# Will this change to a Trainium2 kernel pass its check?

The kernel runs 4 model parts in a row (deberta, fastc, griffin, zamba) on the 8 cores of one Trainium2 chip. It is written with Tile and Bass and kept as a source tree under src/, which a build step joins into one file. The check builds it, runs it in the instruction-level simulator with the race detector on, and compares the outputs with a reference. The source before the change passes.

## The change

~~~diff
--- a/src/common/consts.py
+++ b/src/common/consts.py
@@ -2,7 +2,7 @@
 from src.common.kit import ALU, BF, F32
 EPS = (1e-5, 1e-6)
 def spans(first, last):
-    return [Span("ident", 256, first, last), Span("ident32", 512, first, last), Span("ones", 256, first, last), Span("neghalf", 4, first, last), Span("ones8", 512, first, last), Span("tick", 64, first, last, copies=2), Span("pick", 4 * 104 * 2, first, last)] + [Span(f"eps{e}", 4, first, last) for e in EPS]
+    return [Span("ident", 256, first, last), Span("ident32", 512, first, last), Span("ones", 256, first, last), Span("neghalf", 4, first, last), Span("spare", 4, first, last), Span("ones8", 512, first, last), Span("tick", 64, first, last, copies=2), Span("pick", 4 * 104 * 2, first, last)] + [Span(f"eps{e}", 4, first, last) for e in EPS]
 def diagonal(nc, tile, base=0):
     nc.gpsimd.memset(tile, 1.0)
     nc.gpsimd.affine_select(out=tile, in_=tile, pattern=[[-1, tile.shape[-1]]], compare_op=ALU.is_equal, fill=0.0, base=base, channel_multiplier=1)
--- a/src/common/exchange.py
+++ b/src/common/exchange.py
@@ -15,24 +15,23 @@
     def __init__(self, buf, place, src=None):
         self.buf, self.place, self.src = buf, place, src
 class Window:
-    def __init__(self, kit, dsts, root=None, stream=None):
+    def __init__(self, kit, dsts, root=None):
         self.kit, self.dsts, self.root = kit, dsts, root
-        outs = dsts + ([root.buf] if root else [])
-        self.block = kit.tc.collective(replica_groups=GROUPS, shared_outs=outs, sems=len(outs), stream=stream)
+        outs = [*dsts.values()] + ([root.buf] if root else [])
+        self.block = kit.tc.collective(replica_groups=GROUPS, shared_outs=outs, sems=len(outs))
         self.cc = self.block.__enter__()
-    def post(self, i, src, **pattern):
-        cc, dst = self.cc, self.dsts[i]
-        inc = cc.remote_dma_broadcast_einops(dst, src, remote_sem=cc.sems[i], **pattern)
-        cc.wait_inc(cc.sems[i], inc, acquire=[dst])
-        return self
+        self.sems = dict(zip([*dsts, "root"], self.cc.sems))
+    def post(self, name, src, **pattern):
+        cc, dst, sem = self.cc, self.dsts[name], self.sems[name]
+        inc = cc.remote_dma_broadcast_einops(dst, src, remote_sem=sem, **pattern)
+        cc.wait_inc(sem, inc, acquire=[dst])
     def deliver(self, src):
-        cc, root, sem = self.cc, self.root, self.cc.sems[len(self.dsts)]
+        cc, root, sem = self.cc, self.root, self.sems["root"]
         for arm in self.kit.tc.SwitchCoreId([mybir.EngineType.Pool]):
             rank, pa, mask = route_to_root(arm)
             cc.remote_dma(root.place(rank), src, remote_sem=sem, pid=pa.pnc, routing_id=pa.rid, dma_engine_mask=mask)
             if rank == 0:
                 cc.wait_inc(sem, CORES * ROOT_ENGINES, acquire=[root.buf])
-        return self
     def close(self):
         self.block.__exit__(None, None, None)
 
--- a/src/common/kit.py
+++ b/src/common/kit.py
@@ -20,15 +20,17 @@
         return tile
     def ps(self, bank, shape, dtype=F32):
         return self.arena.ps(bank, shape, dtype)
+    def table(self, func):
+        self.nc.scalar.activation(out=self.sb("spare", [128, 1], F32)[:], in_=self["neghalf"][:], func=func)
     def later(self, *jobs):
         self.jobs += jobs
     def idle(self, count):
         for _ in range(min(count, len(self.jobs))):
             self.jobs.pop(0)()
-    def open(self, *dsts, root=None, stream=None):
+    def open(self, root=None, **dsts):
         if self.window:
             self.window.close()
-        self.window = Window(self, list(dsts), root, stream)
+        self.window = Window(self, dsts, root)
     def __getitem__(self, name):
         return self.t[name]
 
--- a/src/deberta/attention.py
+++ b/src/deberta/attention.py
@@ -8,7 +8,7 @@
     mx, out = Banks(k, [7]), k.sb("d_mix", [128, 2, 2, Q])
     jobs = qkv.rest(k, 6)
     k.nc.vector.memset(out[64:128, 1], 0.0)
-    k.open(k.sb("d_mixr", [128, 2, 8, OWN])[:])
+    k.open(mix=k.sb("d_mixr", [128, 2, 8, OWN])[:])
     sums = {}
     def mix(h, pT):
         at = 64 * (h % 2)
@@ -27,7 +27,7 @@
     turned = [k.sb("sm_pT", [128, softmax.KT, Q], BF) for _ in range(2)]
     units = [unit(h, qt, turned[h % 2]) for h in range(HPC) for qt in range(PER_HEAD)]
     softmax.run(k, units, Banks(k, [0, 2], 2), Banks(k, [4, 5]), jobs, 2)
-    k.window.post(0, out[:].rearrange("p h u q -> p h (u q)"), rearrange="R p h (S t) -> S p h R t")
+    k.window.post("mix", out[:].rearrange("p h u q -> p h (u q)"), rearrange="R p h (S t) -> S p h R t")
     k.stream.advance("d.out", k["d_mixr"][0:1, 0, 0, 0:16])
     warm.keep(k, 3, 20)
 
--- a/src/fastc/attention.py
+++ b/src/fastc/attention.py
@@ -3,10 +3,9 @@
 from src.common.kit import ALU, BF, F32
 from src.fastc.config import EDGE, OWN, WIN
 HALF = 384
-def run(k, root):
+def run(k):
     nc, mx = k.nc, Banks(k, [6, 7])
     out = k.sb("f_mix", [64, 8, WIN])
-    k.open(k.sb("f_mixr", [64, 8, WIN])[:], root=root)
     def mix(half, pT):
         ps = mx.take([128, HALF], F32)
         softmax.mix(k, ps[:64], lambda kt: k["f_va"][:, kt, :], pT)
@@ -23,7 +22,7 @@
     for dst, src in (((slice(1, 8), left), (slice(0, 7), slice(OWN - EDGE, OWN))), ((0, left), (7, slice(OWN - EDGE, OWN))),
                      ((slice(0, 7), right), (slice(1, 8), slice(0, EDGE))), ((7, right), (0, slice(0, EDGE)))):
         nc.gpsimd.tensor_copy(out=out[(slice(None), *dst)], in_=out[(slice(None), *src)])
-    k.window.post(0, out[:].rearrange("p s t -> p (s t)"), rearrange="R p (S t) -> S p R t")
+    k.window.post("mix", out[:].rearrange("p s t -> p (s t)"), rearrange="R p (S t) -> S p R t")
     k.stream.advance("f.out", k["f_mixr"][0:1, 0, 0:16])
     k.window.deliver(k["y0"][:])
     warm.keep(k, 3, 8)
--- a/src/fastc/plan.py
+++ b/src/fastc/plan.py
@@ -16,7 +16,7 @@
         s("f_sign", 8, "d.out", "d.mlp"), s("f_mask", 40, "d.out", "f.conv"), s("f_side", 8, "d.out", "f.conv"),
         s("f_perm", WIN * 2, "d.out", "f.conv"), s("f_diag", TAPS * KD * 256, "d.end", "f.conv"),
         s("f_rot", 384 * 4, "f.qkv", copies=4), s("f_qT", TOKENS * 2, "f.qkv", "f.attn"), s("f_kT", TOKENS * 2, "f.qkv", "f.attn"),
-        s("f_va", 6 * HD * 2, "f.qkv", "f.attn"), s("f_mix", 8 * WIN * 2, "f.attn", "f.out"), s("f_mixr", 8 * WIN * 2, "f.attn", "f.out"),
+        s("f_va", 6 * HD * 2, "f.qkv", "f.attn"), s("f_mix", 8 * WIN * 2, "f.attn", "f.out"), s("f_mixr", 8 * WIN * 2, "f.ffn1", "f.out"),
         s("f_x2", D * 4, "f.out", "f.ffn2"), s("f_sig", KD * WIN * 4, "f.conv"), s("f_uT", KD * WIN * 2, "f.conv"),
         s("f_sT", KD * OWN * 2, "f.conv"), s("f_cv", D * 4, "f.conv"), s("f_x3", D * 4, "f.conv", "f.end"),
         s("f_x4", D * 4, "f.end"), s("f_n5", D * 4, "f.end", copies=2), s("y1", D * 2, "f.end", "g.proj"),
--- a/src/fastc/qkv.py
+++ b/src/fastc/qkv.py
@@ -4,22 +4,22 @@
 from src.common.matmul import accumulate
 from src.fastc.config import D, EDGE, EPS, HD, KD, OWN, TOKENS, WIN
 HALF = TOKENS // 2
-def expect(k):
+def expect(k, root):
     k.t["f_edges"] = every = k.nc.dram_tensor("f_edges", [64, D], F32)
-    k.open(k.sb("f_hall", [128, KD, TOKENS])[:], every[:, :])
+    k.open(root, hall=k.sb("f_hall", [128, KD, TOKENS])[:], edges=every[:, :], mix=k.sb("f_mixr", [64, 8, WIN])[:])
 def gather(k):
     nc, cols, x1 = k.nc, k["f_cols_"], k["f_x1"]
     n, hT = k.sb("f_n", [OWN, D]), k.sb("f_hT", [128, KD, OWN])
     mean, rstd = norms.layer_stats(k, x1[:OWN], EPS)
     norms.normalize(k, n[:], x1[:OWN], mean, rstd)
     norms.turn(k, Banks(k, [4, 5]), n[:], KD, norms.affine_evac(k, hT, lambda f: cols.at("g_a", f), lambda f: cols.at("b_a", f)))
-    k.window.post(0, hT[:], repeat="R p k t -> S p k (R t)")
+    k.window.post("hall", hT[:], repeat="R p k t -> S p k (R t)")
 def edges(k):
     nc, x1 = k.nc, k["f_x1"]
     mine, every = k.sb("f_edge", [2 * EDGE, D], F32), k["f_edges"]
     nc.gpsimd.dma_start(out=mine[:EDGE], in_=x1[:EDGE])
     nc.gpsimd.dma_start(out=mine[EDGE:], in_=x1[OWN - EDGE : OWN])
-    k.window.post(1, mine[:], repeat="R p f -> S (R p) f")
+    k.window.post("edges", mine[:], repeat="R p f -> S (R p) f")
     nc.gpsimd.dma_start(out=x1[OWN : OWN + EDGE], in_=every[ds((k.rank("gpsimd") + 7) % 8 * 8 + EDGE, EDGE), :])
     nc.gpsimd.dma_start(out=x1[OWN + EDGE : WIN], in_=every[ds((k.rank("gpsimd") + 1) % 8 * 8, EDGE), :])
 def project(k):
--- a/src/griffin/channels.py
+++ b/src/griffin/channels.py
@@ -1,10 +1,16 @@
-from src.griffin.config import EXT, HALF, KR, PART
-def expect(k, half, name, root=None):
-    every = k.sb(name, [128, KR, HALF])
-    k.open(every[:, :8, :], every[:, 8:, :], root=root, stream=f"half{half}")
-    return every
-def post_main(k, tile):
-    k.window.post(0, tile[:], repeat="R p t -> S p R t")
-def post_extra(k, tile):
-    k.window.post(1, tile[:EXT], repeat="R (g p) t -> S (R p) g t", sizes={"p": PART})
+from src.common.kit import F32
+from src.griffin.config import EXT, HALF, KD, KR, PART
+def expect(k, root, **more):
+    names = {}
+    for h in range(2):
+        for key in ("u", "t"):
+            every = k.t[f"g_{key}{h}"] = k.sb(f"g_{key}all", [128, KR, HALF])
+            names |= {f"{key}_main{h}": every[:, :8, :], f"{key}_extra{h}": every[:, 8:, :]}
+        k.t[f"g_hall{h}"], k.t[f"g_ss{h}"], k.t[f"g_got{h}"] = k.sb("g_hall", [128, KD, HALF]), k.sb("g_ss8", [8, HALF], F32), k.sb("g_got", [128, KD, HALF])
+        names |= {f"hall{h}": k[f"g_hall{h}"][:], f"ss{h}": k[f"g_ss{h}"][:], f"got{h}": k[f"g_got{h}"][:]}
+    k.open(root, **names, **more)
+def post_main(k, key, half, tile):
+    k.window.post(f"{key}_main{half}", tile[:], repeat="R p t -> S p R t")
+def post_extra(k, key, half, tile):
+    k.window.post(f"{key}_extra{half}", tile[:EXT], repeat="R (g p) t -> S (R p) g t", sizes={"p": PART})
 
--- a/src/griffin/inproj.py
+++ b/src/griffin/inproj.py
@@ -1,4 +1,4 @@
-from src.common import norms, warm
+from src.common import norms
 from src.common.arena import Banks
 from src.common.kit import AF, ALU, F32
 from src.common.matmul import accumulate
@@ -6,7 +6,7 @@
 from src.griffin import channels
 from src.griffin.config import BLOCK, EPS, EXT, HALF, KB, MAIN, OWN, PAD, TOKENS
 def expect(k):
-    k.open(k.sb("g_h", [128, KB, 768])[:], k.sb("g_x", [128, 768])[:])
+    k.open(h=k.sb("g_h", [128, KB, 768])[:], x=k.sb("g_x", [128, 768])[:])
 def gather(k):
     nc, y1 = k.nc, k["y1"]
     sq, ss = k.sb("f_n5", [OWN, BLOCK], F32), k.sb("ln_mv", [128, 2], F32)
@@ -17,11 +17,10 @@
     ynT, y1T = k.sb("g_ynT", [128, KB, OWN]), k.sb("g_y1T", [128, 2, KB, OWN])
     banks = Banks(k, [4, 5])
     norms.turn(k, banks, yn[:], KB, lambda f, ps: nc.vector.tensor_copy(out=ynT[:, f, :], in_=ps))
-    k.window.post(0, ynT[:], repeat="R p k t -> S p k (R t)")
+    k.window.post("h", ynT[:], repeat="R p k t -> S p k (R t)")
     norms.turn(k, banks, y1[:], KB, lambda f, ps: nc.vector.tensor_copy(out=y1T[:, 0, f, :], in_=ps))
     nc.vector.tensor_copy(out=y1T[:, 1], in_=y1T[:, 0])
-    k.window.post(1, y1T[:].rearrange("p c f t -> p (c f) t"), rearrange="R p S t -> S p (R t)")
-    warm.keep(k, 3, 16)
+    k.window.post("x", y1T[:].rearrange("p c f t -> p (c f) t"), rearrange="R p S t -> S p (R t)")
 def prepare(k):
     k.t["g_us"] = [k.sb("g_u", [128, TOKENS + PAD]) for _ in range(2)]
     for t in k["g_us"]:
@@ -45,7 +44,7 @@
         ps = conv.take([128, HALF], F32)
         convolve(k, ps[:n], k[diag][:], u[i][:n, first : first + HALF + PAD], HALF)
         nc.vector.tensor_copy(out=uc[i][:n], in_=ps[:n])
-        post(k, uc[i])
+        post(k, "u", half, uc[i])
     nc.scalar.activation(out=side[0][:], in_=py[:], func=AF.Gelu_apprx_tanh, bias=cols.at("b_y"), scale=1.0)
     nc.scalar.activation(out=side[1][:EXT], in_=pe[:EXT], func=AF.Gelu_apprx_tanh, bias=cols.at("yu_e", part=slice(0, EXT)), scale=1.0)
     return uc, side
--- a/src/griffin/mlp.py
+++ b/src/griffin/mlp.py
@@ -4,12 +4,8 @@
 from src.common.matmul import accumulate
 from src.common.reduce import add_up
 from src.griffin.config import D, EPS, HALF, HID, KD, MH, TOKENS
-def expect(k, half):
-    got = k.sb("g_got", [128, KD, HALF])
-    k.open(got[:], stream=f"half{half}")
-    return got
-def hidden(k, hall, ss8):
-    nc, w = k.nc, k.stream.get("g_gu")
+def hidden(k, half):
+    nc, w, hall, ss8 = k.nc, k.stream.get("g_gu"), k[f"g_hall{half}"], k[f"g_ss{half}"]
     banks = Banks(k, [0, 1, 2, 3])
     hid = k.sb("g_hid", [128, MH, HALF])
     def product(at):
@@ -26,7 +22,7 @@
         nc.gpsimd.tensor_tensor(out=glr[:], in0=gl[:], in1=rb[:], op=ALU.mult)
         nc.vector.tensor_tensor(out=hid[:, m, :], in0=up[:], in1=glr[:], op=ALU.mult)
     return hid
-def down(k, hid):
+def down(k, half, hid):
     nc, w = k.nc, k.stream.get("g_down")
     banks, part = Banks(k, [4, 5, 6, 7]), k.sb("g_part", [128, KD, HALF])
     for f in range(KD):
@@ -36,12 +32,12 @@
             nc.scalar.copy(out=part[:, f, :], in_=ps[:])
         else:
             nc.vector.tensor_copy(out=part[:, f, :], in_=ps[:])
-    k.window.post(0, part[:], rearrange="R p S t -> S p R t")
-def finish(k, half, got):
+    k.window.post(f"got{half}", part[:], rearrange="R p S t -> S p R t")
+def finish(k, half):
     here = slice(half * HALF, (half + 1) * HALF)
     y2T = k["y2T"] if half else k.sb("y2T", [128, TOKENS])
     ps = k.ps(3, [128, HALF], F32)
-    add_up(k, ps[:], got)
+    add_up(k, ps[:], k[f"g_got{half}"])
     k.nc.vector.tensor_tensor(out=y2T[:, here], in0=ps[:], in1=k["g_x1"][:, here], op=ALU.add)
 def rows(k):
     ps, out = k.ps(6, [128, 4, 128], BF), k.sb("g_rows", [128, 4, 128])
--- a/src/griffin/output.py
+++ b/src/griffin/output.py
@@ -1,19 +1,15 @@
 from src.common import rms
 from src.common.kit import ALU, F32
 from src.common.matmul import accumulate
-from src.griffin.config import HALF, KD, KR, TOKENS
-def expect(k, half):
-    hall, ss8 = k.sb("g_hall", [128, KD, HALF]), k.sb("g_ss8", [8, HALF], F32)
-    k.open(hall[:], ss8[:], stream=f"half{half}")
-    return hall, ss8
-def project(k, half, every):
-    nc, cols, w, here = k.nc, k["g_cols_"], k.stream.get("g_wo"), slice(half * HALF, (half + 1) * HALF)
+from src.griffin.config import HALF, KR, TOKENS
+def project(k, half):
+    every, nc, cols, w, here = k[f"g_t{half}"], k.nc, k["g_cols_"], k.stream.get("g_wo"), slice(half * HALF, (half + 1) * HALF)
     x1 = k["g_x1"] if half else k.sb("g_x1", [128, TOKENS], F32)
     ps = k.ps(6, [128, HALF], F32)
     accumulate(nc, ps[:], [(w[:, c, :], every[:, c, :]) for c in range(KR)])
     x1g = k.sb("g_x1g", [128, HALF])
     nc.vector.scalar_tensor_tensor(out=x1[:, here], in0=ps[:], scalar=cols.at("b_o"), in1=k["g_x"][:, here], op0=ALU.add, op1=ALU.add)
     nc.vector.tensor_scalar(out=x1g[:], in0=x1[:, here], scalar1=cols.at("g_m"), scalar2=None, op0=ALU.mult)
-    k.window.post(0, x1g[:], repeat="R p t -> S p R t")
-    k.window.post(1, rms.own_squares(k, "g", 7, [x1[:, here]])[:], repeat="R p t -> S (R p) t")
+    k.window.post(f"hall{half}", x1g[:], repeat="R p t -> S p R t")
+    k.window.post(f"ss{half}", rms.own_squares(k, "g", 7, [x1[:, here]])[:], repeat="R p t -> S (R p) t")
 
--- a/src/griffin/plan.py
+++ b/src/griffin/plan.py
@@ -13,13 +13,13 @@
         s("g_wf", KB * 2 * CH * 2, "f.ffn2", "g.proj"), s("g_gains", 2 * KB * 256, "f.ffn1", "f.ffn2"), s("g_diag", TAPS * 256, "f.ffn1", "g.proj"), s("g_diag_e", TAPS * 64, "f.ffn1", "g.proj"),
         s("g_hc", 8, "f.ffn1", "g.scan"), s("g_hb", 16, "f.ffn1", "g.scan"),
         s("g_side", HROW, "g.proj", "g.scan", copies=4), s("g_u", (TOKENS + PAD) * 2, "g.in", "g.proj", copies=2), s("g_uc", HROW, "g.proj", "g.scan", copies=4),
-        s("g_uall", KR * HROW, "g.in", "g.gate", copies=2), s("g_ts", HROW, "g.scan", "g.out", copies=4), s("g_tall", KR * HROW, "g.proj", "g.out", copies=2),
-        s("g_x1", 2 * ROW, "g.out", "z.out"), s("g_x1g", HROW, "g.out", "g.mlp", copies=2), s("g_hall", KD * HROW, "g.scan", "g.mlp", copies=2),
-        s("g_ss8", 2 * HROW, "g.scan", "g.mlp", copies=2), s("g_got", KD * HROW, "g.out", "z.out", copies=2),
+        s("g_uall", KR * HROW, "g.in", "g.gate", copies=2), s("g_ts", HROW, "g.scan", "g.out", copies=4), s("g_tall", KR * HROW, "g.in", "g.out", copies=2),
+        s("g_x1", 2 * ROW, "g.out", "z.out"), s("g_x1g", HROW, "g.out", "g.mlp", copies=2), s("g_hall", KD * HROW, "g.in", "g.end", copies=2),
+        s("g_ss8", 2 * HROW, "g.in", "g.end", copies=2), s("g_got", KD * HROW, "g.in", "z.out", copies=2),
         s("g_t", 2 * HROW, "g.mlp", "g.end", copies=2), s("g_gl", 2 * HROW, "g.mlp", "g.end", copies=2), s("g_glr", 2 * HROW, "g.mlp", "g.end", copies=2),
         s("g_hid", MH * HROW, "g.mlp", "g.end", copies=2), s("g_part", KD * HROW, "g.down", "z.in", copies=2), s("y2T", ROW, "g.end", "z.out"), s("g_rows", ROW, "z.out", "z.end"),
     ]
-    out += [s("g_" + n, 2 * HROW, "g.gate", "g.scan", copies=2) for n in ("keep", "q", "iu")] + [s("g_" + n, 2 * HROW, "g.gate", "g.scan", copies=4) for n in ("thr", "thi")] + [s("g_trail", 2 * HROW, "g.gate", "g.scan", copies=4)]
+    out += [s("g_" + n, 2 * HROW, "g.gate", "g.scan", copies=2) for n in ("thr", "thi", "keep", "q", "iu")] + [s("g_trail", 2 * HROW, "g.gate", "g.scan", copies=4)]
     out += Columns.spans("g_cols", 25, "d.in", "f.ffn1", "g.end")
     return out + rms.spans("g", HALF, "g.out", "g.end")
 def columns(ins):
--- a/src/griffin/recurrent.py
+++ b/src/griffin/recurrent.py
@@ -1,31 +1,32 @@
-from src.common.arena import Banks
 from src.common.kit import AF, ALU, F32
 from src.common.matmul import accumulate
 from src.griffin import channels
 from src.griffin.config import EXT, HALF, KR, MAIN
 TINY = 1e-30
-def gates(k, every):
-    nc, hb, w = k.nc, k["g_hb"], k.stream.get("g_ri")
-    banks = Banks(k, [0, 1, 2])
-    out = {n: [k.sb("g_" + n, [128, HALF], F32) for _ in range(2)] for n in ("thr", "thi")}
-    def half_tanh(dst, src, bias):
-        nc.scalar.activation(out=dst, in_=src, func=AF.Tanh, bias=bias, scale=0.5)
-    for at, n in ((0, MAIN), (MAIN, MAIN), (2 * MAIN, 2 * EXT)):
-        ps = banks.take([128, HALF], F32)
-        accumulate(nc, ps[:n], [(w[:, c, at : at + n], every[:, c, :]) for c in range(KR)])
-        if n == MAIN:
-            half_tanh(out["thr" if at == 0 else "thi"][0][:], ps[:], hb[:, at // MAIN : at // MAIN + 1])
-        else:
-            half_tanh(out["thr"][1][:EXT], ps[:EXT], hb[:EXT, 2:3])
-            half_tanh(out["thi"][1][:EXT], ps[EXT : 2 * EXT], hb[EXT : 2 * EXT, 2:3])
+def gates(k, half, banks):
+    w, every, out = k.stream.get("g_ri"), k[f"g_u{half}"], []
+    for (at, n), bank in zip(((0, MAIN), (2 * MAIN, 2 * EXT), (MAIN, MAIN)), banks):
+        ps = k.ps(bank, [128, HALF], F32)
+        accumulate(k.nc, ps[:n], [(w[:, c, at : at + n], every[:, c, :]) for c in range(KR)])
+        out.append(ps)
     return out
-def scan(k, half, th, ucs, sides):
+def decay(k, sums):
+    act, hb, hc = k.nc.scalar.activation, k["g_hb"], k["g_hc"]
+    thr, thi, keep = ([k.sb("g_" + n, [128, HALF], F32) for _ in range(2)] for n in ("thr", "thi", "keep"))
+    r, extra, i = sums
+    e, f = slice(0, EXT), slice(EXT, 2 * EXT)
+    act(out=thr[0][:], in_=r[:], func=AF.Tanh, bias=hb[:, 0:1], scale=0.5)
+    act(out=keep[0][:], in_=thr[0][:], func=AF.Exp, bias=hc[:, 0:1], scale=hc[:, 0:1])
+    act(out=thr[1][e], in_=extra[e], func=AF.Tanh, bias=hb[e, 2:3], scale=0.5)
+    act(out=keep[1][e], in_=thr[1][e], func=AF.Exp, bias=hc[e, 1:2], scale=hc[e, 1:2])
+    act(out=thi[1][e], in_=extra[f], func=AF.Tanh, bias=hb[f, 2:3], scale=0.5)
+    act(out=thi[0][:], in_=i[:], func=AF.Tanh, bias=hb[:, 1:2], scale=0.5)
+    return keep, thi
+def scan(k, half, sums, ucs, sides):
     nc, dve, pool = k.nc, k.nc.vector, k.nc.gpsimd
     part = (MAIN, EXT)
-    keep, q, iu, trail = ([k.sb("g_" + x, [128, HALF], F32) for _ in part] for x in ("keep", "q", "iu", "trail"))
-    for i, n in enumerate(part):
-        hc = k["g_hc"][:n, i : i + 1]
-        nc.scalar.activation(out=keep[i][:n], in_=th["thr"][i][:n], func=AF.Exp, bias=hc, scale=hc)
+    keep, thi = decay(k, sums)
+    q, iu, trail = ([k.sb("g_" + x, [128, HALF], F32) for _ in part] for x in ("q", "iu", "trail"))
     dve.scalar_tensor_tensor(out=q[0][:], in0=keep[0][:], scalar=-0.25, in1=keep[0][:], op0=ALU.mult, op1=ALU.mult)
     dve.tensor_scalar(out=q[0][:], in0=q[0][:], scalar1=0.25, scalar2=TINY, op0=ALU.add, op1=ALU.max)
     e = slice(0, EXT)
@@ -34,8 +35,8 @@
     pool.tensor_scalar(out=q[1][e], in0=q[1][e], scalar1=1.0, scalar2=TINY, op0=ALU.min, op1=ALU.max)
     for i, n in enumerate(part):
         nc.scalar.activation(out=q[i][:n], in_=q[i][:n], func=AF.Sqrt)
-    dve.scalar_tensor_tensor(out=iu[0][:], in0=th["thi"][0][:], scalar=1.0, in1=ucs[0][:], op0=ALU.add, op1=ALU.mult)
-    pool.tensor_scalar(out=iu[1][e], in0=th["thi"][1][e], scalar1=1.0, scalar2=1.0, op0=ALU.add, op1=ALU.mult)
+    dve.scalar_tensor_tensor(out=iu[0][:], in0=thi[0][:], scalar=1.0, in1=ucs[0][:], op0=ALU.add, op1=ALU.mult)
+    pool.tensor_scalar(out=iu[1][e], in0=thi[1][e], scalar1=1.0, scalar2=1.0, op0=ALU.add, op1=ALU.mult)
     pool.tensor_tensor(out=iu[1][e], in0=iu[1][e], in1=ucs[1][e], op=ALU.mult)
     dve.tensor_tensor(out=iu[0][:], in0=iu[0][:], in1=q[0][:], op=ALU.mult)
     pool.tensor_tensor(out=iu[1][e], in0=iu[1][e], in1=q[1][e], op=ALU.mult)
@@ -44,6 +45,6 @@
         dve.tensor_tensor_scan(out=trail[i][:n], data0=keep[i][:n], data1=iu[i][:n], initial=start, op0=ALU.mult, op1=ALU.add)
         ts = k.sb("g_ts", [128, HALF])
         dve.tensor_tensor(out=ts[:n], in0=trail[i][:n], in1=sides[i][:n], op=ALU.mult)
-        post(k, ts)
+        post(k, "t", half, ts)
     k.t["g_trails"] = trail
 
--- a/src/schedule.py
+++ b/src/schedule.py
@@ -1,7 +1,7 @@
 from contextlib import ExitStack
 from src.common import consts, export, mlp, warm
 from src.common.arena import Arena
-from src.common.kit import ALU, Kit, ds
+from src.common.kit import AF, ALU, Kit, ds
 from src.common.stream import Stream
 from src.deberta import attention as d_attention
 from src.deberta import inputs as d_inputs
@@ -52,10 +52,10 @@
     z_inputs.build(k)
 def fastc(k):
     y0 = export.rows(k, 0, 96, 768)
-    f_qkv.expect(k)
+    f_qkv.expect(k, y0)
     f_ffn.first(k, lambda: build_later_layers(k))
     f_qkv.run(k)
-    f_attention.run(k, y0)
+    f_attention.run(k)
     export.store(k, 0, y0)
     f_output.run(k)
     f_conv.run(k)
@@ -64,42 +64,33 @@
     g_inproj.expect(k)
     f_tail.run(k)
 def griffin(k):
+    y1 = export.rows(k, 1, 96, 512)
     z_inputs.fold_weights(k)
     g_inproj.gather(k)
+    g_channels.expect(k, y1, **z_inproj.destinations(k))
     g_inproj.prepare(k)
-    y1 = export.rows(k, 1, 96, 512)
     k.idle(6)
-    u, parts = [], []
+    parts = [g_inproj.project(k, half) for half in range(2)]
+    k.window.deliver(k["y1"][:])
+    k.table(AF.Exp)
+    k.idle(4)
+    sums = [g_recurrent.gates(k, half, banks) for half, banks in enumerate(((0, 1, 2), (3, 4, 7)))]
     for half in range(2):
-        u.append(g_channels.expect(k, half, "g_uall", y1 if half else None))
-        parts.append(g_inproj.project(k, half))
-    k.window.deliver(k["y1"][:])
-    k.idle(4)
-    gates = [g_recurrent.gates(k, u[half]) for half in range(2)]
-    ts = []
+        g_recurrent.scan(k, half, sums[half], *parts[half])
     for half in range(2):
-        ts.append(g_channels.expect(k, half, "g_tall"))
-        g_recurrent.scan(k, half, gates[half], *parts[half])
-    ahead = []
-    for half in range(2):
-        ahead.append(g_output.expect(k, half))
-        g_output.project(k, half, ts[half])
+        g_output.project(k, half)
         k.idle(2)
     export.store(k, 1, y1)
-    got = g_mlp.expect(k, 0)
-    g_mlp.down(k, g_mlp.hidden(k, *ahead[0]))
-    return got, ahead[1]
+    g_mlp.down(k, 0, g_mlp.hidden(k, 0))
 def gate(k):
     k.idle(8)
     z_inproj.gate(k)
-def zamba(k, got, ahead):
+def zamba(k):
     y2, y3 = export.columns(k, 2, 4, 128), export.columns(k, 3, 2, 256)
-    z_inproj.expect(k)
-    hid = g_mlp.hidden(k, *ahead)
-    g_mlp.finish(k, 0, got)
+    hid = g_mlp.hidden(k, 1)
+    g_mlp.finish(k, 0)
     z_inproj.gather(k)
-    rest = g_mlp.expect(k, 1)
-    g_mlp.down(k, hid)
+    g_mlp.down(k, 1, hid)
     z_inproj.norm_factor(k)
     k.idle(len(k.jobs) - 8)
     z_inproj.project(k)
@@ -108,12 +99,13 @@
     z_output.expect(k, y2)
     z_ssd.run(k, lambda: gate(k))
     z_output.squares(k)
-    g_mlp.finish(k, 1, rest)
+    g_mlp.finish(k, 1)
     z_output.project(k)
     k.window.deliver(g_mlp.rows(k)[:])
     export.store(k, 2, y2)
-    k.open(root=y3)
-    k.window.deliver(z_output.finish(k)[:]).close()
+    k.open(y3)
+    k.window.deliver(z_output.finish(k)[:])
+    k.window.close()
     export.store(k, 3, y3)
 def run(tc, ins, outs):
     k = Kit(tc, ins, outs)
@@ -129,5 +121,6 @@
         load_inputs(k)
         deberta(k)
         fastc(k)
-        zamba(k, *griffin(k))
+        griffin(k)
+        zamba(k)
 
--- a/src/zamba/inproj.py
+++ b/src/zamba/inproj.py
@@ -4,12 +4,12 @@
 from src.common.matmul import accumulate
 from src.common.taps import convolve
 from src.zamba.config import BLOCK, CH, EPS, HEADS, KB, PAD, STATE, TILES, TOKENS
-def expect(k):
-    k.open(k.sb("z_h", [128, KB, TOKENS])[:], k.sb("z_ss8", [8, TOKENS], F32)[:])
+def destinations(k):
+    return {"z_h": k.sb("z_h", [128, KB, TOKENS])[:], "z_ss": k.sb("z_ss8", [8, TOKENS], F32)[:]}
 def gather(k):
     own = k["y2T"][:, :TOKENS]
-    k.window.post(0, own, repeat="R p t -> S p R t")
-    k.window.post(1, rms.own_squares(k, "z", 7, [own])[:], repeat="R p t -> S (R p) t")
+    k.window.post("z_h", own, repeat="R p t -> S p R t")
+    k.window.post("z_ss", rms.own_squares(k, "z", 7, [own])[:], repeat="R p t -> S (R p) t")
 def norm_factor(k):
     return rms.spread(k, "z", 6, k["z_ss8"], BLOCK, EPS)
 def residual(k):
--- a/src/zamba/output.py
+++ b/src/zamba/output.py
@@ -5,7 +5,7 @@
 from src.common.reduce import add_up
 from src.zamba.config import EPS, FT, HEADS, INNER, TOKENS
 def squares(k):
-    k.window.post(1, rms.own_squares(k, "zo", 6, [m[:] for m in k["z_mgs"]])[:], repeat="R p t -> S (R p) t")
+    k.window.post("ss", rms.own_squares(k, "zo", 6, [m[:] for m in k["z_mgs"]])[:], repeat="R p t -> S (R p) t")
 def project(k):
     nc, mo = k.nc, k["z_mo"]
     banks, part = Banks(k, [0, 1, 2, 3]), k.sb("z_part", [128, FT, TOKENS])
@@ -17,7 +17,7 @@
             nc.scalar.copy(out=part[:, f, :], in_=ps[:])
         else:
             nc.vector.tensor_copy(out=part[:, f, :], in_=ps[:])
-    k.window.post(0, part[:].rearrange("p f t -> p (f t)"), rearrange="R p (S n) -> S p R n")
+    k.window.post("got", part[:].rearrange("p f t -> p (f t)"), rearrange="R p (S n) -> S p R n")
 def finish(k):
     nc, rb = k.nc, rms.spread(k, "zo", 7, k["zo_ss8"], INNER, EPS)
     red = k.ps(0, [128, 2 * TOKENS], F32)
@@ -33,5 +33,5 @@
     nc.vector.tensor_copy(out=out[:], in_=ps[:])
     return out
 def expect(k, root):
-    k.open(k.sb("z_got", [128, 8, 2 * TOKENS])[:], k.sb("zo_ss8", [8, TOKENS], F32)[:], root=root)
+    k.open(root, got=k.sb("z_got", [128, 8, 2 * TOKENS])[:], ss=k.sb("zo_ss8", [8, TOKENS], F32)[:])
 
--- a/src/zamba/plan.py
+++ b/src/zamba/plan.py
@@ -8,7 +8,7 @@
 def spans():
     s = Span
     out = [
-        s("z_h", KB * ROW, "g.mlp", "z.ssd"), s("z_ss8", 2 * ROW, "g.mlp", "z.proj"), s("z_x", 2 * ROW, "z.proj", "z.end"), s("z_wf", KB * COLS * 2, "g.in", "z.ssd"), s("z_gains", 2 * KB * 256, "f.ffn1", "z.ssd"),
+        s("z_h", KB * ROW, "g.in", "z.ssd"), s("z_ss8", 2 * ROW, "g.in", "z.proj"), s("z_x", 2 * ROW, "z.proj", "z.end"), s("z_wf", KB * COLS * 2, "g.in", "z.ssd"), s("z_gains", 2 * KB * 256, "f.ffn1", "z.ssd"),
         s("z_diag", TAPS * TILES * 256, "f.ffn1", "z.conv"), s("z_mask", 384 * 2, "d.end", "z.ssd"), s("z_sel", HEADS * 512, "d.end", "z.ssd"), s("z_one", 4 * TOKENS, "d.end", "z.ssd"),
         s("z_negA", 4, "f.ffn1", "z.ssd"), s("z_skip", 4 * HEADS, "f.ffn1", "z.ssd"), s("z_skip16", 2 * HEADS, "d.in", "f.ffn1"),
         s("z_gz", HEADS * ROW, "z.ssd"), s("z_t", 2 * ROW, "z.ssd", copies=3), s("z_u", TILES * (TOKENS + PAD + 1) * 2, "z.proj", "z.conv"),
~~~

## Review

Nothing has been read yet. The change merges several collective windows into fewer and lengthens several spans. This call asks how src/common/arena.py places spans, hands out copies and assigns PSUM banks.

~~~text
$ cat -n src/common/arena.py | sed -n '1,64p'
1	import random
2	from concourse import bass
3	SBUF_BYTES = 192 * 1024
4	BANK_BYTES = 2048
5	BANKS = 8
6	ALIGN = 32
7	TRIES = 400
8	class Span:
9	    def __init__(self, name, nbytes, first, last=None, copies=1):
10	        self.name, self.first, self.last, self.copies = name, first, last or first, copies
11	        self.nbytes = -(-nbytes // ALIGN) * ALIGN
12	def lay_out(spans, stages):
13	    at = {s: i for i, s in enumerate(stages)}
14	    named = {}
15	    for s in spans:
16	        one = named.setdefault(s.name, (s.nbytes, s.copies, []))
17	        assert one[:2] == (s.nbytes, s.copies) and at[s.first] <= at[s.last], s.name
18	        one[2].append((at[s.first], at[s.last]))
19	    def size(item):
20	        return item[1][0] * item[1][1]
21	    def life(item):
22	        return sum(b - a + 1 for a, b in item[1][2])
23	    seed = random.Random(1)
24	    for _ in range(TRIES):
25	        by_size, by_life, noise = seed.uniform(0.5, 2.5), seed.uniform(0, 3), seed.uniform(0, 1)
26	        order = sorted(named.items(), key=lambda x: -(size(x) ** by_size) * life(x) ** by_life * seed.uniform(1 - noise / 2, 1 + noise))
27	        plan, peak = place(order)
28	        if peak <= SBUF_BYTES:
29	            return plan
30	    raise AssertionError("no plan fits")
31	def place(items):
32	    placed, plan = [], {}
33	    for name, (nbytes, copies, lives) in items:
34	        size = nbytes * copies
35	        busy = sorted((o, o + n) for o, n, other in placed if any(x <= b and a <= y for a, b in lives for x, y in other))
36	        off = 0
37	        for lo, hi in busy:
38	            if off + size <= lo:
39	                break
40	            off = max(off, hi)
41	        placed.append((off, size, lives))
42	        plan[name] = (off, nbytes, copies)
43	    return plan, max(o + n for o, n, _ in placed)
44	class Arena:
45	    def __init__(self, tc, stack, spans, stages):
46	        self.plan = lay_out(spans, stages)
47	        self.turn = {}
48	        self.sbuf = stack.enter_context(tc.tile_pool(name="arena", bufs=1))
49	        self.psum = stack.enter_context(tc.tile_pool(name="banks", bufs=1, space=bass.MemoryType.PSUM))
50	    def sb(self, name, shape, dtype):
51	        off, nbytes, copies = self.plan[name]
52	        i = self.turn.get(name, 0)
53	        self.turn[name] = i + 1
54	        return self.sbuf.tile(shape, dtype, name=f"{name}_{i}", tag=f"{name}_{i}", offset=off + nbytes * (i % copies))
55	    def ps(self, bank, shape, dtype):
56	        i = self.turn["bank"] = self.turn.get("bank", 0) + 1
57	        return self.psum.tile(shape, dtype, name=f"ps{i}", tag=f"ps{i}", offset=bank * BANK_BYTES)
58	class Banks:
59	    def __init__(self, kit, banks, width=1):
60	        self.kit, self.banks, self.width, self.i = kit, banks, width, 0
61	    def take(self, shape, dtype):
62	        bank = self.banks[self.i % len(self.banks)]
63	        self.i += 1
64	        return self.kit.ps(bank, shape, dtype)
~~~

src/common/arena.py lines 31-43 place by stage intervals; line 54 hands out copies by count and line 57 places PSUM tiles by bank. This call asks which stages run and in what order in src/schedule.py.

~~~text
$ cat -n src/schedule.py | sed -n '1,80p'
1	from contextlib import ExitStack
2	from src.common import consts, export, mlp, warm
3	from src.common.arena import Arena
4	from src.common.kit import ALU, Kit, ds
5	from src.common.stream import Stream
6	from src.deberta import attention as d_attention
7	from src.deberta import inputs as d_inputs
8	from src.deberta import mlp as d_mlp
9	from src.deberta import output as d_output
10	from src.deberta import plan as d_plan
11	from src.deberta import qkv as d_qkv
12	from src.deberta.config import STAGES as D_STAGES
13	from src.fastc import attention as f_attention
14	from src.fastc import conv as f_conv
15	from src.fastc import ffn as f_ffn
16	from src.fastc import inputs as f_inputs
17	from src.fastc import output as f_output
18	from src.fastc import plan as f_plan
19	from src.fastc import qkv as f_qkv
20	from src.fastc import tail as f_tail
21	from src.fastc.config import STAGES as F_STAGES
22	from src.griffin import channels as g_channels
23	from src.griffin import inproj as g_inproj
24	from src.griffin import inputs as g_inputs
25	from src.griffin import mlp as g_mlp
26	from src.griffin import output as g_output
27	from src.griffin import plan as g_plan
28	from src.griffin import recurrent as g_recurrent
29	from src.griffin.config import STAGES as G_STAGES
30	from src.zamba import inproj as z_inproj
31	from src.zamba import inputs as z_inputs
32	from src.zamba import output as z_output
33	from src.zamba import plan as z_plan
34	from src.zamba import ssd as z_ssd
35	from src.zamba.config import STAGES as Z_STAGES
36	STAGES = D_STAGES + F_STAGES + G_STAGES + Z_STAGES
37	def load_inputs(k):
38	    d_inputs.load(k)
39	    f_inputs.load(k)
40	    g_inputs.load(k)
41	    z_inputs.load(k)
42	def deberta(k):
43	    d_inputs.turn_x(k)
44	    d_qkv.first(k)
45	    d_attention.run(k)
46	    f_inputs.patterns(k)
47	    d_output.run(k)
48	    d_mlp.run(k, lambda: f_inputs.build(k))
49	    z_inputs.patterns(k)
50	def build_later_layers(k):
51	    g_inputs.build(k)
52	    z_inputs.build(k)
53	def fastc(k):
54	    y0 = export.rows(k, 0, 96, 768)
55	    f_qkv.expect(k)
56	    f_ffn.first(k, lambda: build_later_layers(k))
57	    f_qkv.run(k)
58	    f_attention.run(k, y0)
59	    export.store(k, 0, y0)
60	    f_output.run(k)
61	    f_conv.run(k)
62	    g_inputs.fold_weights(k)
63	    f_ffn.second(k, lambda: k.idle(4))
64	    g_inproj.expect(k)
65	    f_tail.run(k)
66	def griffin(k):
67	    z_inputs.fold_weights(k)
68	    g_inproj.gather(k)
69	    g_inproj.prepare(k)
70	    y1 = export.rows(k, 1, 96, 512)
71	    k.idle(6)
72	    u, parts = [], []
73	    for half in range(2):
74	        u.append(g_channels.expect(k, half, "g_uall", y1 if half else None))
75	        parts.append(g_inproj.project(k, half))
76	    k.window.deliver(k["y1"][:])
77	    k.idle(4)
78	    gates = [g_recurrent.gates(k, u[half]) for half in range(2)]
79	    ts = []
80	    for half in range(2):
~~~

The order of the layers in src/schedule.py was asked for by the look before. Its second half is needed too, since some of the merged windows sit there. This call asks what griffin, zamba and run do after line 80.

~~~text
$ cat -n src/schedule.py | sed -n '81,132p'
81	        ts.append(g_channels.expect(k, half, "g_tall"))
82	        g_recurrent.scan(k, half, gates[half], *parts[half])
83	    ahead = []
84	    for half in range(2):
85	        ahead.append(g_output.expect(k, half))
86	        g_output.project(k, half, ts[half])
87	        k.idle(2)
88	    export.store(k, 1, y1)
89	    got = g_mlp.expect(k, 0)
90	    g_mlp.down(k, g_mlp.hidden(k, *ahead[0]))
91	    return got, ahead[1]
92	def gate(k):
93	    k.idle(8)
94	    z_inproj.gate(k)
95	def zamba(k, got, ahead):
96	    y2, y3 = export.columns(k, 2, 4, 128), export.columns(k, 3, 2, 256)
97	    z_inproj.expect(k)
98	    hid = g_mlp.hidden(k, *ahead)
99	    g_mlp.finish(k, 0, got)
100	    z_inproj.gather(k)
101	    rest = g_mlp.expect(k, 1)
102	    g_mlp.down(k, hid)
103	    z_inproj.norm_factor(k)
104	    k.idle(len(k.jobs) - 8)
105	    z_inproj.project(k)
106	    z_inproj.residual(k)
107	    z_inproj.convolution(k)
108	    z_output.expect(k, y2)
109	    z_ssd.run(k, lambda: gate(k))
110	    z_output.squares(k)
111	    g_mlp.finish(k, 1, rest)
112	    z_output.project(k)
113	    k.window.deliver(g_mlp.rows(k)[:])
114	    export.store(k, 2, y2)
115	    k.open(root=y3)
116	    k.window.deliver(z_output.finish(k)[:]).close()
117	    export.store(k, 3, y3)
118	def run(tc, ins, outs):
119	    k = Kit(tc, ins, outs)
120	    k.add, k.ds = ALU.add, ds
121	    with ExitStack() as stack:
122	        spans = consts.spans(STAGES[0], STAGES[-1]) + warm.spans(STAGES[0], STAGES[-1]) + mlp.spans("d.mlp", "f.ffn2") + d_plan.spans() + f_plan.spans() + g_plan.spans() + z_plan.spans()
123	        loads = d_plan.loads(k.ins) + f_plan.loads(k.ins) + g_plan.loads(k.ins) + z_plan.loads(k)
124	        k.arena = Arena(tc, stack, spans + [load.span() for load in loads], STAGES)
125	        k.stream = Stream(k, loads)
126	        stack.enter_context(tc.manual_schedule())
127	        consts.build(k)
128	        warm.build(k)
129	        load_inputs(k)
130	        deberta(k)
131	        fastc(k)
132	        zamba(k, *griffin(k))
~~~

The griffin plan is changed in the lives of g_tall, g_hall, g_ss8, g_got and in the copies of g_thr and g_thi. This call asks which stages and spans src/griffin/plan.py declares in full.

~~~text
$ cat -n src/griffin/plan.py | sed -n '1,60p'
1	from src.common import rms
2	from src.common.arena import Span
3	from src.common.columns import Columns, row, rows_of
4	from src.common.stream import Load
5	from src.griffin.config import BLOCK, CH, D, HALF, HID, KB, KD, KR, MAIN, MH, OWN, PAD, PART, TAPS, TOKENS
6	ROW = TOKENS * 2
7	HROW = HALF * 2
8	def spans():
9	    s = Span
10	    out = [
11	        s("g_yn", BLOCK * 2, "g.in"), s("g_ynT", KB * OWN * 2, "g.in"), s("g_y1T", 2 * KB * OWN * 2, "g.in"),
12	        s("g_h", KB * 768 * 2, "f.ffn2", "g.proj"), s("g_x", 768 * 2, "f.ffn2", "g.out"),
13	        s("g_wf", KB * 2 * CH * 2, "f.ffn2", "g.proj"), s("g_gains", 2 * KB * 256, "f.ffn1", "f.ffn2"), s("g_diag", TAPS * 256, "f.ffn1", "g.proj"), s("g_diag_e", TAPS * 64, "f.ffn1", "g.proj"),
14	        s("g_hc", 8, "f.ffn1", "g.scan"), s("g_hb", 16, "f.ffn1", "g.scan"),
15	        s("g_side", HROW, "g.proj", "g.scan", copies=4), s("g_u", (TOKENS + PAD) * 2, "g.in", "g.proj", copies=2), s("g_uc", HROW, "g.proj", "g.scan", copies=4),
16	        s("g_uall", KR * HROW, "g.in", "g.gate", copies=2), s("g_ts", HROW, "g.scan", "g.out", copies=4), s("g_tall", KR * HROW, "g.proj", "g.out", copies=2),
17	        s("g_x1", 2 * ROW, "g.out", "z.out"), s("g_x1g", HROW, "g.out", "g.mlp", copies=2), s("g_hall", KD * HROW, "g.scan", "g.mlp", copies=2),
18	        s("g_ss8", 2 * HROW, "g.scan", "g.mlp", copies=2), s("g_got", KD * HROW, "g.out", "z.out", copies=2),
19	        s("g_t", 2 * HROW, "g.mlp", "g.end", copies=2), s("g_gl", 2 * HROW, "g.mlp", "g.end", copies=2), s("g_glr", 2 * HROW, "g.mlp", "g.end", copies=2),
20	        s("g_hid", MH * HROW, "g.mlp", "g.end", copies=2), s("g_part", KD * HROW, "g.down", "z.in", copies=2), s("y2T", ROW, "g.end", "z.out"), s("g_rows", ROW, "z.out", "z.end"),
21	    ]
22	    out += [s("g_" + n, 2 * HROW, "g.gate", "g.scan", copies=2) for n in ("keep", "q", "iu")] + [s("g_" + n, 2 * HROW, "g.gate", "g.scan", copies=4) for n in ("thr", "thi")] + [s("g_trail", 2 * HROW, "g.gate", "g.scan", copies=4)]
23	    out += Columns.spans("g_cols", 25, "d.in", "f.ffn1", "g.end")
24	    return out + rms.spans("g", HALF, "g.out", "g.end")
25	def columns(ins):
26	    def v(name):
27	        return ins["griffin_" + name]
28	    entries = [("g_a", rows_of(v("g_a"))), ("taps", [(0, v("taps")[:, :MAIN])]), ("taps_e", [(0, v("taps")[:, MAIN:])])]
29	    entries += [(n, row(v(n)[:MAIN])) for n in ("b_y", "b_u", "b_r", "b_i", "rate", "b_o", "g_m")]
30	    entries += [(n + m + "_e", row(v("b_" + n)[MAIN:], v("b_" + m)[MAIN:])) for n, m in ("yu", "ri")]
31	    return Columns("g_cols", entries + [("rate_e", row(v("rate")[MAIN:]))])
32	def loads(ins):
33	    every = slice(None)
34	    def w(name):
35	        return ins["griffin_" + name]
36	    def tiles(name):
37	        return w(name).rearrange("(k p) n -> p k n", p=128)
38	    def channels(name, cols, at):
39	        src, n = w(name)[:, cols], cols.stop - cols.start
40	        main = src.rearrange("(r c) n -> c r n", c=CH)[:MAIN]
41	        out = [((every, slice(0, 8), slice(at, at + n)), main)]
42	        for r in range(8):
43	            extra = src[r * CH + MAIN : (r + 1) * CH, :].rearrange("(g p) n -> p g n", p=PART)
44	            out.append(((slice(r * PART, (r + 1) * PART), slice(8, KR), slice(at, at + n)), extra))
45	        return out
46	    main, ext = slice(0, MAIN), slice(MAIN, CH)
47	    both, at = [], 0
48	    for name, cols in (("w_y", main), ("w_u", main), ("w_y", ext), ("w_u", ext)):
49	        both.append(((every, every, slice(at, at + cols.stop - cols.start)), tiles(name)[:, :, cols]))
50	        at += cols.stop - cols.start
51	    gates, at = [], 0
52	    for name, cols in (("w_r", main), ("w_i", main), ("w_r", ext), ("w_i", ext)):
53	        gates += channels(name, cols, at)
54	        at += cols.stop - cols.start
55	    gu = [((every, every, slice(i * HID, (i + 1) * HID)), tiles(n)) for i, n in enumerate(("w_mgate", "w_mup"))]
56	    return [
57	        Load("g_yu", [128, KD, 2 * CH], both, "f.qkv", "f.ffn2"), Load("g_ri", [128, KR, 2 * CH], gates, "f.qkv", "g.gate"),
58	        Load("g_wo", [128, KR, 128], channels("w_o", slice(0, 128), 0), "f.qkv", "g.out"), Load("g_gu", [128, KD, 2 * HID], gu, "f.qkv", "g.end"),
59	        Load("g_down", [128, MH, D], [((every, every, every), tiles("w_mdown"))], "f.qkv", "z.in"),
60	    ]
~~~

src/griffin/plan.py lines 16-22 gave the old lives and copies. Hazards open: SBUF fit of longer lives, program order against stage lives, banks 3, 4 and 7, thr and thi copies, t and got overwrites. This call asks which constants and stages set the sizes.

~~~text
$ grep -rnE '^[A-Z][A-Z0-9_, ]* = ' src
src/griffin/config.py:1:TOKENS, D, BLOCK, WIDTH, FF = 512, 1024, 512, 1280, 3072
src/griffin/config.py:2:OWN = 96
src/griffin/config.py:3:HALF = TOKENS // 2
src/griffin/config.py:4:CH, MAIN, EXT, PART = 160, 128, 32, 16
src/griffin/config.py:5:KB, KR, KD = BLOCK // 128, WIDTH // 128, D // 128
src/griffin/config.py:6:HID = FF // 8
src/griffin/config.py:7:MH = HID // 128
src/griffin/config.py:8:TAPS, PAD = 4, 3
src/griffin/config.py:9:EPS = 1e-6
src/griffin/config.py:10:STAGES = ["g.in", "g.proj", "g.gate", "g.scan", "g.out", "g.mlp", "g.down", "g.end"]
src/griffin/config.py:11:ALL = ("core_a", "core_b", "hbm")
src/griffin/config.py:12:SPEC = {f"griffin_{m}": (None, ALL) for m in ("w_y", "w_u", "w_r", "w_i", "w_o", "w_mgate", "w_mup", "taps")}
src/griffin/recurrent.py:6:TINY = 1e-30
src/griffin/plan.py:6:ROW = TOKENS * 2
src/griffin/plan.py:7:HROW = HALF * 2
src/deberta/config.py:1:TOKENS, D, FF, HEADS, HD = 768, 768, 3072, 12, 64
src/deberta/config.py:2:OWN = 96
src/deberta/config.py:3:HPC = 3
src/deberta/config.py:4:WID = HPC * HD
src/deberta/config.py:5:Q = 384
src/deberta/config.py:6:KD, KF = D // 128, FF // 128
src/deberta/config.py:7:EPS = 1e-5
src/deberta/config.py:8:POS = 2 * TOKENS - 1
src/deberta/config.py:9:STAGES = ["d.in", "d.qkv", "d.attn", "d.out", "d.mlp", "d.end"]
src/deberta/config.py:10:FOUR = ("core_a", "core_b")
src/deberta/config.py:11:SPEC = {
src/deberta/plan.py:6:GAINS = {"ga": "g_a", "gm": "g_m", "bm": "b_m"}
src/deberta/plan.py:7:ROWS = {"bo": "b_o", "ba": "b_a", "bdown": "b_down"}
src/deberta/plan.py:8:BAND = TOKENS + Q - 128
src/deberta/attention.py:6:PER_HEAD = Q // softmax.QT
src/deberta/qkv.py:7:PARTS = ((0, 128), (128, 64))
src/schedule.py:36:STAGES = D_STAGES + F_STAGES + G_STAGES + Z_STAGES
src/common/warm.py:3:N = 512
src/common/kit.py:3:BF, F32 = mybir.dt.bfloat16, mybir.dt.float32
src/common/kit.py:4:AF, ALU = mybir.ActivationFunctionType, mybir.AluOpType
src/common/arena.py:3:SBUF_BYTES = 192 * 1024
src/common/arena.py:4:BANK_BYTES = 2048
src/common/arena.py:5:BANKS = 8
src/common/arena.py:6:ALIGN = 32
src/common/arena.py:7:TRIES = 400
(89 lines in all)
~~~

The constants give HALF 256, so HROW is 512 bytes, with KR 10, KD 8 and KB 4 in griffin; the list was cut before fastc and zamba. This call asks which PSUM banks and SBUF tiles src/griffin/inproj.py uses in gather, prepare and project, where it advances the stage, and whether it uses warm elsewhere.

~~~text
$ cat -n src/griffin/inproj.py | sed -n '1,51p'
1	from src.common import norms, warm
2	from src.common.arena import Banks
3	from src.common.kit import AF, ALU, F32
4	from src.common.matmul import accumulate
5	from src.common.taps import convolve
6	from src.griffin import channels
7	from src.griffin.config import BLOCK, EPS, EXT, HALF, KB, MAIN, OWN, PAD, TOKENS
8	def expect(k):
9	    k.open(k.sb("g_h", [128, KB, 768])[:], k.sb("g_x", [128, 768])[:])
10	def gather(k):
11	    nc, y1 = k.nc, k["y1"]
12	    sq, ss = k.sb("f_n5", [OWN, BLOCK], F32), k.sb("ln_mv", [128, 2], F32)
13	    nc.scalar.activation(out=sq[:], in_=y1[:], func=AF.Square, accum_out=ss[:OWN, 0:1])
14	    rstd = norms.rstd_of(k, ss[:OWN, 0:1], OWN, EPS, 1.0 / BLOCK)
15	    yn = k.sb("g_yn", [OWN, BLOCK])
16	    nc.vector.tensor_scalar(out=yn[:], in0=y1[:], scalar1=rstd, scalar2=None, op0=ALU.mult)
17	    ynT, y1T = k.sb("g_ynT", [128, KB, OWN]), k.sb("g_y1T", [128, 2, KB, OWN])
18	    banks = Banks(k, [4, 5])
19	    norms.turn(k, banks, yn[:], KB, lambda f, ps: nc.vector.tensor_copy(out=ynT[:, f, :], in_=ps))
20	    k.window.post(0, ynT[:], repeat="R p k t -> S p k (R t)")
21	    norms.turn(k, banks, y1[:], KB, lambda f, ps: nc.vector.tensor_copy(out=y1T[:, 0, f, :], in_=ps))
22	    nc.vector.tensor_copy(out=y1T[:, 1], in_=y1T[:, 0])
23	    k.window.post(1, y1T[:].rearrange("p c f t -> p (c f) t"), rearrange="R p S t -> S p (R t)")
24	    warm.keep(k, 3, 16)
25	def prepare(k):
26	    k.t["g_us"] = [k.sb("g_u", [128, TOKENS + PAD]) for _ in range(2)]
27	    for t in k["g_us"]:
28	        k.nc.vector.memset(t[:, :PAD], 0.0)
29	def project(k, half):
30	    nc, cols, wf, h, u = k.nc, k["g_cols_"], k["g_wf"], k["g_h"], k["g_us"]
31	    banks, first = Banks(k, [0, 1, 2, 3]), half * HALF
32	    def product(at, n):
33	        ps = banks.take([128, HALF], F32)
34	        accumulate(nc, ps[:n], [(wf[:, f, at : at + n], h[:, f, first : first + HALF]) for f in range(KB)])
35	        return ps
36	    here = slice(PAD + first, PAD + first + HALF)
37	    side, uc = ([k.sb(name, [128, HALF]) for _ in range(2)] for name in ("g_side", "g_uc"))
38	    pu = product(MAIN, MAIN)
39	    nc.vector.tensor_scalar(out=u[0][:, here], in0=pu[:], scalar1=cols.at("b_u"), scalar2=None, op0=ALU.add)
40	    pe = product(2 * MAIN, 2 * EXT)
41	    nc.scalar.add(out=u[1][:EXT, here], in_=pe[EXT : 2 * EXT], add=cols.at("yu_e", part=slice(EXT, 2 * EXT)))
42	    py = product(0, MAIN)
43	    conv = Banks(k, [4, 5])
44	    for i, (diag, n, post) in enumerate((("g_diag", MAIN, channels.post_main), ("g_diag_e", EXT, channels.post_extra))):
45	        ps = conv.take([128, HALF], F32)
46	        convolve(k, ps[:n], k[diag][:], u[i][:n, first : first + HALF + PAD], HALF)
47	        nc.vector.tensor_copy(out=uc[i][:n], in_=ps[:n])
48	        post(k, uc[i])
49	    nc.scalar.activation(out=side[0][:], in_=py[:], func=AF.Gelu_apprx_tanh, bias=cols.at("b_y"), scale=1.0)
50	    nc.scalar.activation(out=side[1][:EXT], in_=pe[:EXT], func=AF.Gelu_apprx_tanh, bias=cols.at("yu_e", part=slice(0, EXT)), scale=1.0)
51	    return uc, side
~~~

src/griffin/inproj.py lines 31 and 43 use banks 0 to 2 and 4 to 5 before the gates. This call asks which spans src/zamba/plan.py holds at g.in to z.out beside the longer z_h and z_ss8.

~~~text
$ cat -n src/zamba/plan.py | sed -n '1,40p'
1	from src.common import rms
2	from src.common.arena import Span
3	from src.common.columns import Columns, row, rows_of
4	from src.common.kit import ds
5	from src.common.stream import Load
6	from src.zamba.config import CH, COLS, FT, HEADS, INNER, KB, PAD, STATE, TAPS, TILES, TOKENS
7	ROW = TOKENS * 2
8	def spans():
9	    s = Span
10	    out = [
11	        s("z_h", KB * ROW, "g.mlp", "z.ssd"), s("z_ss8", 2 * ROW, "g.mlp", "z.proj"), s("z_x", 2 * ROW, "z.proj", "z.end"), s("z_wf", KB * COLS * 2, "g.in", "z.ssd"), s("z_gains", 2 * KB * 256, "f.ffn1", "z.ssd"),
12	        s("z_diag", TAPS * TILES * 256, "f.ffn1", "z.conv"), s("z_mask", 384 * 2, "d.end", "z.ssd"), s("z_sel", HEADS * 512, "d.end", "z.ssd"), s("z_one", 4 * TOKENS, "d.end", "z.ssd"),
13	        s("z_negA", 4, "f.ffn1", "z.ssd"), s("z_skip", 4 * HEADS, "f.ffn1", "z.ssd"), s("z_skip16", 2 * HEADS, "d.in", "f.ffn1"),
14	        s("z_gz", HEADS * ROW, "z.ssd"), s("z_t", 2 * ROW, "z.ssd", copies=3), s("z_u", TILES * (TOKENS + PAD + 1) * 2, "z.proj", "z.conv"),
15	        s("z_uc", TILES * ROW, "z.conv", "z.ssd"), s("z_dt", 2 * ROW, "z.proj", "z.ssd", copies=3), s("z_run", 64, "z.ssd"),
16	        s("z_G", 384 * 2, "z.ssd"), s("z_fade", 384 * 2, "z.ssd", copies=4), s("z_link", 384 * 2, "z.ssd", copies=2),
17	        s("z_vd", 2 * HEADS * 256, "z.ssd"), s("z_mg", 2 * ROW, "z.ssd", copies=8), s("z_mo", HEADS * ROW, "z.ssd", "z.out"),
18	        s("z_part", FT * ROW, "z.out"), s("z_got", 16 * ROW, "z.conv", "z.end"), s("zo_ss8", 2 * ROW, "z.conv", "z.end"), s("z_yt", 4 * ROW, "z.end"), s("y3T", 2 * ROW, "z.end"), s("z_rows", 2 * ROW, "z.end"),
19	    ]
20	    out += Columns.spans("z_cols", 16 + TAPS * TILES + HEADS + 2, "d.in", "f.ffn1", "z.end")
21	    return out + rms.spans("z", TOKENS, "g.end", "z.ssd") + rms.spans("zo", TOKENS, "z.ssd", "z.end")
22	def columns(k):
23	    def v(name):
24	        return k.ins["zamba_" + name]
25	    group = (k.rank("sync") // 4) * STATE
26	    at = [k.rank("sync") * CH + i * 128 for i in range(HEADS)] + [group + INNER, group + INNER + 2 * STATE]
27	    entries = [("g_a", rows_of(v("g_a")))] + [(f"taps{i}", [(0, v("taps")[:, ds(c, 128)])]) for i, c in enumerate(at)]
28	    return Columns("z_cols", entries + [("g_o", rows_of(v("g_o"))), ("dt_bias", row(v("dt_bias"))), ("a_log", row(v("a_log")))])
29	def loads(k):
30	    every = slice(None)
31	    def tiles(name):
32	        return k.ins["zamba_" + name].rearrange("(k p) n -> p k n", p=128)
33	    z, u, wo, group = tiles("w_z"), tiles("w_u"), tiles("w_o"), (k.rank("sync") // 4) * STATE
34	    pg = [((every, every, slice(i * STATE, (i + 1) * STATE)), u[:, :, ds(group + INNER + 2 * i * STATE, STATE)]) for i in range(2)]
35	    out = [
36	        Load("z_v", [128, 2 * KB, CH], [((every,) * 3, u[:, :, ds(k.rank("sync") * CH, CH)])], "f.out", "z.in"),
37	        Load("z_z", [128, 2 * KB, CH], [((every,) * 3, z)], "f.out", "z.ssd"),
38	        Load("z_pg", [128, 2 * KB, 2 * STATE], pg, "f.out", "z.in"), Load("z_dtw", [128, 2 * KB, HEADS], [((every,) * 3, tiles("w_dt"))], "f.out", "z.in"),
39	    ]
40	    return out + [Load(f"z_wo{i}", [128, HEADS, 1024], [((every,) * 3, wo[:, :, i * 1024 : (i + 1) * 1024])], "f.conv", "z.out") for i in range(2)]
~~~

The change allocates before k.idle(6) instead of after. This call asks which spans the queued griffin jobs touch and how many are queued.

~~~text
$ cat -n src/griffin/inputs.py | sed -n '1,26p'
1	from src.common.bundle import Bundle
2	from src.common.fold import gains, jobs
3	from src.common.kit import AF, ALU, F32
4	from src.common.taps import diagonals
5	from src.griffin.config import CH, EXT, KB, MAIN, TAPS
6	from src.griffin.plan import columns
7	def load(k):
8	    k.t["g_cols_"] = cols = columns(k.ins)
9	    small = Bundle(k, "g_small")
10	    cols.load(k, small)
11	    small.start()
12	def build(k):
13	    nc, cols = k.nc, k["g_cols_"]
14	    cols.build(k, 1)
15	    gains(k, "g_gains", 2 * KB, lambda i: cols.at("g_a", i))
16	    diagonals(k, k.sb("g_diag", [128, TAPS, 128])[:], MAIN, lambda j: cols.at("taps", j))
17	    diagonals(k, k.sb("g_diag_e", [EXT, TAPS, EXT])[:], EXT, lambda j: cols.at("taps_e", j))
18	    hc, hb = k.sb("g_hc", [128, 2], F32), k.sb("g_hb", [128, 3], F32)
19	    for i, (key, n) in enumerate((("rate", MAIN), ("rate_e", EXT))):
20	        nc.scalar.activation(out=hc[:n, i : i + 1], in_=cols.at(key), func=AF.Softplus)
21	        nc.vector.tensor_scalar(out=hc[:n, i : i + 1], in0=hc[:n, i : i + 1], scalar1=-4.0, scalar2=None, op0=ALU.mult)
22	    for i, (key, n) in enumerate((("b_r", MAIN), ("b_i", MAIN), ("ri_e", 2 * EXT))):
23	        nc.vector.tensor_scalar(out=hb[:n, i : i + 1], in0=cols.at(key), scalar1=0.5, scalar2=None, op0=ALU.mult)
24	def fold_weights(k):
25	    wf = k.sb("g_wf", [128, KB, 2 * CH])
26	    k.later(*jobs(k, wf, lambda: k.stream.get("g_yu"), "g_gains", KB))
~~~

src/griffin/inputs.py line 26 queues KB jobs, which src/schedule.py line 63 can run in fastc. This call asks in src/griffin/recurrent.py how the scan reads keep, thi, uc and trail before the change, so that two copies of thr and thi can be judged.

~~~text
$ cat -n src/griffin/recurrent.py | sed -n '7,48p'
7	def gates(k, every):
8	    nc, hb, w = k.nc, k["g_hb"], k.stream.get("g_ri")
9	    banks = Banks(k, [0, 1, 2])
10	    out = {n: [k.sb("g_" + n, [128, HALF], F32) for _ in range(2)] for n in ("thr", "thi")}
11	    def half_tanh(dst, src, bias):
12	        nc.scalar.activation(out=dst, in_=src, func=AF.Tanh, bias=bias, scale=0.5)
13	    for at, n in ((0, MAIN), (MAIN, MAIN), (2 * MAIN, 2 * EXT)):
14	        ps = banks.take([128, HALF], F32)
15	        accumulate(nc, ps[:n], [(w[:, c, at : at + n], every[:, c, :]) for c in range(KR)])
16	        if n == MAIN:
17	            half_tanh(out["thr" if at == 0 else "thi"][0][:], ps[:], hb[:, at // MAIN : at // MAIN + 1])
18	        else:
19	            half_tanh(out["thr"][1][:EXT], ps[:EXT], hb[:EXT, 2:3])
20	            half_tanh(out["thi"][1][:EXT], ps[EXT : 2 * EXT], hb[EXT : 2 * EXT, 2:3])
21	    return out
22	def scan(k, half, th, ucs, sides):
23	    nc, dve, pool = k.nc, k.nc.vector, k.nc.gpsimd
24	    part = (MAIN, EXT)
25	    keep, q, iu, trail = ([k.sb("g_" + x, [128, HALF], F32) for _ in part] for x in ("keep", "q", "iu", "trail"))
26	    for i, n in enumerate(part):
27	        hc = k["g_hc"][:n, i : i + 1]
28	        nc.scalar.activation(out=keep[i][:n], in_=th["thr"][i][:n], func=AF.Exp, bias=hc, scale=hc)
29	    dve.scalar_tensor_tensor(out=q[0][:], in0=keep[0][:], scalar=-0.25, in1=keep[0][:], op0=ALU.mult, op1=ALU.mult)
30	    dve.tensor_scalar(out=q[0][:], in0=q[0][:], scalar1=0.25, scalar2=TINY, op0=ALU.add, op1=ALU.max)
31	    e = slice(0, EXT)
32	    pool.tensor_tensor(out=q[1][e], in0=keep[1][e], in1=keep[1][e], op=ALU.mult)
33	    pool.tensor_scalar(out=q[1][e], in0=q[1][e], scalar1=-0.25, scalar2=0.25, op0=ALU.mult, op1=ALU.add)
34	    pool.tensor_scalar(out=q[1][e], in0=q[1][e], scalar1=1.0, scalar2=TINY, op0=ALU.min, op1=ALU.max)
35	    for i, n in enumerate(part):
36	        nc.scalar.activation(out=q[i][:n], in_=q[i][:n], func=AF.Sqrt)
37	    dve.scalar_tensor_tensor(out=iu[0][:], in0=th["thi"][0][:], scalar=1.0, in1=ucs[0][:], op0=ALU.add, op1=ALU.mult)
38	    pool.tensor_scalar(out=iu[1][e], in0=th["thi"][1][e], scalar1=1.0, scalar2=1.0, op0=ALU.add, op1=ALU.mult)
39	    pool.tensor_tensor(out=iu[1][e], in0=iu[1][e], in1=ucs[1][e], op=ALU.mult)
40	    dve.tensor_tensor(out=iu[0][:], in0=iu[0][:], in1=q[0][:], op=ALU.mult)
41	    pool.tensor_tensor(out=iu[1][e], in0=iu[1][e], in1=q[1][e], op=ALU.mult)
42	    for i, (n, post) in enumerate(zip(part, (channels.post_main, channels.post_extra))):
43	        start = k["g_trails"][i][:n, HALF - 1 :] if half else 0.0
44	        dve.tensor_tensor_scan(out=trail[i][:n], data0=keep[i][:n], data1=iu[i][:n], initial=start, op0=ALU.mult, op1=ALU.add)
45	        ts = k.sb("g_ts", [128, HALF])
46	        dve.tensor_tensor(out=ts[:n], in0=trail[i][:n], in1=sides[i][:n], op=ALU.mult)
47	        post(k, ts)
48	    k.t["g_trails"] = trail
~~~

src/griffin/recurrent.py lines 26-48 show thr and thi dead before the next half. This call asks the zamba constants with which the SBUF sums can be formed.

~~~text
$ grep -rnE '^[A-Z][A-Z0-9_, ]* = ' src/zamba
src/zamba/config.py:1:TOKENS, D, BLOCK, INNER, STATE = 256, 2048, 1024, 4096, 128
src/zamba/config.py:2:HEADS, HD = 4, 128
src/zamba/config.py:3:CH = HEADS * HD
src/zamba/config.py:4:KB = BLOCK // 128
src/zamba/config.py:5:TILES = HEADS + 2
src/zamba/config.py:6:COLS = 2 * CH + 2 * STATE + HEADS
src/zamba/config.py:7:FT = D // 128
src/zamba/config.py:8:TAPS, PAD = 4, 3
src/zamba/config.py:9:EPS = 1e-5
src/zamba/config.py:10:STAGES = ["z.in", "z.proj", "z.conv", "z.ssd", "z.out", "z.end"]
src/zamba/config.py:11:ALL = ("core_a", "core_b", "hbm")
src/zamba/config.py:12:SPEC = {"zamba_w_z": (None, ALL), "zamba_w_dt": (None, ALL), "zamba_w_o": (ALL, None)}
src/zamba/inputs.py:7:FAR = -1.0e30
src/zamba/plan.py:7:ROW = TOKENS * 2
src/zamba/ssd.py:4:BLOCKS = ((0, 0, 256), (1, 256, 128))
~~~

The zamba constants are read by the look before. The SBUF sum at g.gate still lacks the spans built in common files. This call asks how many bytes consts, warm, norms, rms, vectors, columns and mlp declare.

~~~text
$ grep -rnE 'Span\(|^WARM|^N = |neghalf' src/common
src/common/warm.py:3:N = 512
src/common/warm.py:5:    return [Span("zeros", 2 * N, first, last)]
src/common/stream.py:13:        return Span("w_" + self.name, self.nbytes, self.when, self.until)
src/common/mlp.py:8:    return [Span("mlp_act", 2 * CHUNK, first, last, copies=3)]
src/common/rms.py:4:    return [Span(f"{prefix}_sq", 2 * n, first, last, copies=2), Span(f"{prefix}_ss", 4 * n, first, last), 
src/common/rms.py:5:            Span(f"{prefix}_rms", 4 * n, first, last), Span(f"{prefix}_rb", 4 * n, first, last)]
src/common/consts.py:5:    return [Span("ident", 256, first, last), Span("ident32", 512, first, last), Span("ones", 256, first, last), Span("neghalf", 4, first, last), Span("ones8", 512, first, last), Span("tick", 64, first, last, copies=2), Span("pick", 4 * 104 * 2, first, last)] + [Span(f"eps{e}", 4, first, last) for
src/common/consts.py:17:    nc.gpsimd.memset(k.sb("neghalf", [128, 1], F32)[:], -0.5)
src/common/vectors.py:5:    return [Span(f"{prefix}_{name}", 2 * n, first, last) for name, n in sizes.items()]
src/common/columns.py:14:        return [Span(name + "_rows", 256, build_first, build_last), Span(name, 4 * n, build_first, last)]
src/common/softmax.py:9:        Span("sm_s", KEYS * 4, first, last, copies=3),
src/common/softmax.py:10:        Span("sm_p", KEYS * 2, first, last, copies=3),
src/common/softmax.py:11:        Span("sm_max", 4, first, last, copies=4), Span("sm_sum", 4, first, last, copies=4),
src/common/softmax.py:12:        Span("sm_pT", KT * queries * 2, first, last, copies=2),
src/common/norms.py:5:WARM_BANK, WARM = 3, 10
src/common/norms.py:7:    return [Span("ln_stats", 48, first, last, copies=2), Span("ln_mv", 8, first, last, copies=2), Span("ln_rstd", 4, first, last, copies=2)]
src/common/norms.py:11:    nc.gpsimd.tensor_tensor(out=r[:n], in0=r[:n], in1=k["neghalf"][:n], op=ALU.pow)
~~~

The src/common lines gave some of the missing span sizes. Still open: whether src/common/arena.py packs the longer lives. This call asks what the check reports for the changed kernel.

## Verdict

1. The change merges windows, keeps one semaphore per destination but looks it up by name, opens griffin destinations before prepare, and moves the tanh work into scan.
2. Overwrites: the griffin halves formerly posted into windows of at most two broadcast destinations. Now one opening lists those of both halves, with zamba's z_h and z_ss8; the two halves take separate copies, so no buffer receives twice.
3. Counts: the griffin window wants 17 slots (7 per half, 2, 1); each slot has one post or the root delivery. Total semaphore supply was not read.
4. Banks: project uses 0, 1, 2, 4 and 5 before the gates; sums use 0, 1, 2 and 3, 4, 7. No idle job or printed PSUM allocation intervenes before decay; output uses 6 and 7 afterwards.
5. Copies: thr and thi die inside each half, so two suffice. The four griffin fold jobs fit the idle(4) in fastc before the early opening.
6. SBUF weighs most. At g.gate: zamba 97472, griffin 86464, constants 2624 and zeros 1024 give 187584 of 196608 bytes. This fits by sum, though the packing was not computed and fragmentation remains open.
7. Likely every ordering holds and the packing succeeds.

Forecast: passes.

## The check

~~~text
tile_stack_deberta_fastc_griffin_zamba.py: 50 modules, 1710 lines
Relative error of output 0 in the simulator: 3.490e-03
Relative error of output 1 in the simulator: 4.742e-03
Relative error of output 2 in the simulator: 7.241e-03
Relative error of output 3 in the simulator: 8.332e-03
1 passed
~~~

## What the pass rests on

The check passed, with relative errors from 3.490e-03 to 8.332e-03 and no race printed, so the packing left open did fit. The merged griffin window leaves sixteen broadcast counts open together, and Window.sems keeps them apart. Does the kernel fail when every destination of one window counts on a single slot while the root keeps its own?

Window.sems in src/common/exchange.py gives each destination of a window its own slot, so a reader's count can be reached by that destination's sends and no other destination's. The merge puts posts of formerly separate windows into one; hall and edges in fastc, and u_main and u_extra of one griffin half, shared a window already. With one slot for all destinations, a fast core's later send, such as edges after hall in fastc or u_extra0 after u_main0 in griffin, can stand in for a slow core's missing earlier send, and the reader starts before its bytes have arrived.

~~~diff
--- a/src/common/exchange.py
+++ b/src/common/exchange.py
@@ -20,7 +20,7 @@
         outs = [*dsts.values()] + ([root.buf] if root else [])
         self.block = kit.tc.collective(replica_groups=GROUPS, shared_outs=outs, sems=len(outs))
         self.cc = self.block.__enter__()
-        self.sems = dict(zip([*dsts, "root"], self.cc.sems))
+        self.sems = dict.fromkeys(dsts, self.cc.sems[0]) | {"root": self.cc.sems[-1]}
     def post(self, name, src, **pattern):
         cc, dst, sem = self.cc, self.dsts[name], self.sems[name]
         inc = cc.remote_dma_broadcast_einops(dst, src, remote_sem=sem, **pattern)
~~~

The build succeeds and the run stops with the race detector's SemaphoreRace, or otherwise RaceCondition, likely first on the fastc window where hall and edges share one slot.

~~~text
tile_stack_deberta_fastc_griffin_zamba.py: 50 modules, 1710 lines
E   concourse.bass_interp.WorkerRaceCondition: Worker process crashed during simulation: 2 (exit code 1), 4 (exit code 1), 5 (exit code 1), 6 (exit code 1), 7 (exit code 1)
E   Worker 5 raised bass_rust.SemaphoreRace: PE (I-12364) waits for semaphore $124 collective_1_88 >= 16, which can be met by core 2 (I-1473) (incremented it to 2), core 2 (I-1577) (incremented it to 4), core 5 (I-1473) (incremented it to 6), core 5 (I-1577) (incremented it to 8), core 6 (I-1473) (incremented it to 10), core 6 (I-1577) (incremented it to 12), core 1 (I-1473) (incremented it to 14), core 1 (I-1577) (incremented it to 16) and also by core 2 (I-1577) (incremented it to 4), core 5 (I-1473) (incremented it to 6), core 5 (I-1577) (incremented it to 8), core 6 (I-1473) (incremented it to 10), core 6 (I-1577) (incremented it to 12), core 1 (I-1473) (incremented it to 14), core 1 (I-1577) (incremented it to 16), core 4 (I-1473) (incremented it to 18): on hardware the wait may pass after either.
E   (The other workers' errors are in this exception's `raised`, and on stderr.)
1 failed
~~~

## Why

In src/common/exchange.py, the changed Window.sems gives each destination name of a window its own slot, as cc.sems[i] did before the change; post sends on that slot and announces the arrivals on it. The changed kernel passed. With all destinations of a window on the first slot, worker 5 raised SemaphoreRace: PE's wait for collective_1_88 >= 16 could be met by I-1473 and I-1577 of cores 2, 5, 6 and 1, or without I-1473 of core 2 but with I-1473 of core 4. The message names no tile, so the guess of hall and edges stays unconfirmed. The runs do not isolate the banks, the copies of g_thr and g_thi, or the longer spans. In these runs, one slot per destination within a window held, and one slot shared by a window's destinations failed.

Read before the verdict: src/common/arena.py:1-64, src/schedule.py:1-80, src/schedule.py:81-132, src/griffin/plan.py:1-60, src/griffin/inproj.py:1-51, src/zamba/plan.py:1-40, src/griffin/inputs.py:1-26, src/griffin/recurrent.py:7-48.
